# Will this change to a Trainium2 kernel pass its check?

The kernel runs 3 model parts in a row (tinyllama, hgrn, minicpm2) on the 8 cores of one Trainium2 chip. It is written with Tile and Bass and kept as a source tree under src/, which a build step joins into one file. The check builds it, runs it in the instruction-level simulator with the race detector on, and compares the outputs with a reference. The source before the change passes.

## The change

~~~diff
--- a/src/common/boxes.py
+++ b/src/common/boxes.py
@@ -27,9 +27,11 @@
         self.row_turn[c] += 1
         return box[:]
     def outputs(self):
+        flat = self.hidden(COUNT - 1)[0:BLOCK].rearrange("p r i t -> p (r i t)")
         n = CORES * 2 * P
-        flat = [self.hid[0:BLOCK, i * n : (i + 1) * n] for i in range(self.hid.shape[1] // n)]
-        return [x.rearrange("p (r f) -> p r f", r=CORES) for x in flat]
+        spare = self.wide[COUNT - 1][1 - self.turn[COUNT - 1] % 2]
+        places = [flat[:, i : i + n] for i in range(0, flat.shape[1], n)] + [spare[0:BLOCK].rearrange("p r j t -> p (r j t)")]
+        return [x.rearrange("p (r f) -> p r f", r=CORES) for x in places]
     def spare(self, c):
         n = CORES * 2
         return self.hid[:, n * STARTS[c] : n * (STARTS[c] + WIDTHS[c])].rearrange("p (r j t) -> p r j t", r=CORES, j=2)
--- a/src/minicpm2/ffn.py
+++ b/src/minicpm2/ffn.py
@@ -16,7 +16,7 @@
     return [
         Load(w_down, strips(w_down[:, 0 : HID_TILES - 1, :], rows(src[0:full, :]), 3) + strips(w_down[SKIP:P, HID_TILES - 1, :], src[full:HID, :], 3)),
     ]
-def run(kit):
+def run(kit, meanwhile):
     nc = kit.nc
     gate, up = kit.kept.pop("m_w_gu")
     x1 = kit.kept["m_x1"]
@@ -40,6 +40,7 @@
     nc.scalar.activation(act[:], both[:, 0], ACT.Silu)
     nc.vector.tensor_mul(hid[:], act[:], both[:, 1])
     down(kit, kit.kept.pop("m_w_down"), hid)
+    meanwhile()
 def down(kit, w_down, hid):
     nc = kit.nc
     last, got = kit.take("m_last"), kit.boxes.next(0, B, KT)
--- a/src/schedule.py
+++ b/src/schedule.py
@@ -38,8 +38,7 @@
         with tc.manual_schedule(engines={PE, POOL}):
             first_loads(kit)
             first_layer(kit)
-            second_layer(kit)
-            third_layer(kit)
+            third_layer(kit, second_layer(kit))
 def first_loads(kit):
     push = kit.stream.push
     push(t_embed.loads(kit))
@@ -97,25 +96,20 @@
     t_ffn.close(kit, 1)
     h_enter.send(kit, 1)
     h_enter.send_sums(kit, 1)
-    h_oproj.run(kit, 0)
     push(m_ffn.loads(kit) + m_qkv.loads(kit) + m_oproj.loads(kit), after=project(kit, 1))
-    behind = h_ffn.gate_up(kit, 0)
-    behind.held = True
-    up = behind.steps()
-    steps.run(up[:2])
-    h_oproj.run(kit, 1)
-    behind.held = False
-    behind.send()
-    steps.run(up[2:])
-    ahead = h_ffn.gate_up(kit, 1)
-    up = ahead.steps()
+    for c in range(COUNT):
+        h_oproj.run(kit, c)
+    behind, ahead = (h_ffn.gate_up(kit, c) for c in range(COUNT))
+    steps.run(behind.steps()[:2])
     m_setup.blanks(kit)
-    steps.run(up)
-    with kit.tc.issue_after(ahead.made.ins):
+    steps.run(ahead.steps())
+    steps.run(behind.steps()[2:])
+    with kit.tc.issue_after(behind.made.ins):
         m_qkv.double(kit)
-    for c in range(COUNT):
-        steps.run(h_ffn.down(kit, c).steps())
+    rest = h_ffn.down(kit, 0).steps()
+    steps.run(h_ffn.down(kit, 1).steps())
     m_qkv.enter(kit)
+    return rest
 def project(kit, c):
     groups = h_project.steps(kit, c)
     first = groups[0]()
@@ -123,16 +117,15 @@
     steps.run(groups[1:])
     h_oproj.send(kit, c, after=kept)
     return first
-def third_layer(kit):
+def third_layer(kit, rest):
     done = Outputs(kit)
-    toks = [done.turn(c, kit.kept["h_y"][c]) for c in range(COUNT)]
     outputs.store_kept(kit, 0, kit.outs[0])
     kit.stream.push(m_cache.value_loads(kit) + m_ffn.down_loads(kit), after=m_qkv.run(kit))
     m_attention.scores(kit)
     m_attention.mix(kit)
-    mark = m_oproj.run(kit, meanwhile=lambda: outputs.store_kept(kit, 1, kit.outs[0]))
+    mark = m_oproj.run(kit, meanwhile=lambda: steps.run(rest))
     for c in range(COUNT):
-        done.store(c, toks[c], kit.outs[1], after=mark)
-    m_ffn.run(kit)
+        done.store(c, done.turn(c, kit.kept["h_y"][c]), kit.outs[1], after=mark)
+    m_ffn.run(kit, meanwhile=lambda: outputs.store_kept(kit, 1, kit.outs[0]))
     m_close.run(kit)
 
~~~

## Review

The diff rewrites Boxes.outputs in src/common/boxes.py so that it places its pieces in hidden(COUNT - 1) and one box of self.wide[COUNT - 1]. This look reads the whole class: where do hid, wide, turn and hidden lie, and which boxes share bytes with the new places?

~~~text
$ cat -n src/common/boxes.py | sed -n '1,60p'
1	from src.common.arena import Buf, each
2	from src.common.chunks import BLOCK, COUNT, STARTS, T, TOKENS, WIDTHS
3	from src.common.types import BF16, CORES, P
4	HID_TILES = 4
5	PLAN = [
6	    *[b for i in range(2) for b in each(f"box{i}", (P, CORES, 2, T), BF16, "start", "end")],
7	    *[b for i in range(2) for b in each(f"row_box{i}", (CORES, 2, T), BF16, "start", "end")],
8	    Buf("hid_box", (P, CORES * HID_TILES * TOKENS), BF16, "start", "end"),
9	]
10	class Boxes:
11	    def __init__(self, arena):
12	        self.wide = [[arena.take(f"box{i}{c}") for i in range(2)] for c in range(COUNT)]
13	        self.rows = [[arena.take(f"row_box{i}{c}") for i in range(2)] for c in range(COUNT)]
14	        self.hid = arena.take("hid_box")
15	        self.turn, self.row_turn = [0] * COUNT, [0] * COUNT
16	    def all(self):
17	        pairs = [box for kind in (self.wide, self.rows) for pair in kind for box in pair]
18	        return [box[:] for box in (*pairs, self.hid)]
19	    def next(self, c, width=None, parts=2):
20	        box = self.wide[c][self.turn[c] % 2]
21	        self.turn[c] += 1
22	        width = width or WIDTHS[c]
23	        flat = box[:].rearrange("p r j t -> p (r j t)")
24	        return flat[:, 0 : CORES * parts * width].rearrange("p (r j t) -> p r j t", r=CORES, j=parts)
25	    def next_row(self, c):
26	        box = self.rows[c][self.row_turn[c] % 2]
27	        self.row_turn[c] += 1
28	        return box[:]
29	    def outputs(self):
30	        n = CORES * 2 * P
31	        flat = [self.hid[0:BLOCK, i * n : (i + 1) * n] for i in range(self.hid.shape[1] // n)]
32	        return [x.rearrange("p (r f) -> p r f", r=CORES) for x in flat]
33	    def spare(self, c):
34	        n = CORES * 2
35	        return self.hid[:, n * STARTS[c] : n * (STARTS[c] + WIDTHS[c])].rearrange("p (r j t) -> p r j t", r=CORES, j=2)
36	    def hidden(self, c):
37	        n = CORES * HID_TILES
38	        return self.hid[:, n * STARTS[c] : n * (STARTS[c] + WIDTHS[c])].rearrange("p (r i t) -> p r i t", r=CORES, i=HID_TILES)
~~~

Those lines show hidden(c) and spare(c) as slices of hid_box, and next(c) alternating two wide boxes by turn; sharing by time is not shown. The diff also reorders src/schedule.py. This look reads that file's layers: which steps stand before third_layer?

~~~text
$ cat -n src/schedule.py | sed -n '60,139p'
60	    loads = t_ffn.loads(kit)
61	    push(vectors(kit) + m_cache.key_loads(kit) + loads[:4])
62	    t_attention.start(kit)
63	    t_attention.scores(kit, 2)
64	    t_attention.scores(kit, 1)
65	    t_attention.mix(kit, 2)
66	    t_attention.scores(kit, 0)
67	    t_attention.mix(kit, 1)
68	    t_oproj.send(kit, 1)
69	    t_attention.mix(kit, 0)
70	    t_oproj.send(kit, 0)
71	    kit.vectors.finish()
72	    h_project.biases(kit)
73	    m_setup.matrices(kit)
74	    evac = Evac(kit.nc)
75	    m_cache.turn_keys(kit, evac, range(0, 6))
76	    for c in range(COUNT):
77	        t_oproj.run(kit, c)
78	    m_cache.turn_keys(kit, evac, range(6, 12))
79	    wave = t_ffn.gate_up(kit, 0).wave_steps(4)
80	    mark = wave[0]()
81	    push(loads[4:] + t_ffn.down_loads(kit) + h_project.loads(kit) + h_oproj.loads(kit) + h_ffn.loads(kit), after=mark)
82	    steps.run(wave[1:])
83	    t_ffn.down(kit, 0)
84	def second_layer(kit):
85	    push = kit.stream.push
86	    wave = t_ffn.gate_up(kit, 1).wave_steps(4)
87	    steps.run(wave[:1])
88	    h_enter.fold_gain(kit)
89	    steps.run(wave[1:3])
90	    t_ffn.close(kit, 0)
91	    h_enter.send(kit, 0)
92	    steps.run(wave[3:])
93	    push(h_ffn.down_loads(kit))
94	    h_enter.send_sums(kit, 0)
95	    t_ffn.down(kit, 1)
96	    project(kit, 0)
97	    t_ffn.close(kit, 1)
98	    h_enter.send(kit, 1)
99	    h_enter.send_sums(kit, 1)
100	    h_oproj.run(kit, 0)
101	    push(m_ffn.loads(kit) + m_qkv.loads(kit) + m_oproj.loads(kit), after=project(kit, 1))
102	    behind = h_ffn.gate_up(kit, 0)
103	    behind.held = True
104	    up = behind.steps()
105	    steps.run(up[:2])
106	    h_oproj.run(kit, 1)
107	    behind.held = False
108	    behind.send()
109	    steps.run(up[2:])
110	    ahead = h_ffn.gate_up(kit, 1)
111	    up = ahead.steps()
112	    m_setup.blanks(kit)
113	    steps.run(up)
114	    with kit.tc.issue_after(ahead.made.ins):
115	        m_qkv.double(kit)
116	    for c in range(COUNT):
117	        steps.run(h_ffn.down(kit, c).steps())
118	    m_qkv.enter(kit)
119	def project(kit, c):
120	    groups = h_project.steps(kit, c)
121	    first = groups[0]()
122	    kept = outputs.keep(kit, c, kit.kept["h_in"][c][0])
123	    steps.run(groups[1:])
124	    h_oproj.send(kit, c, after=kept)
125	    return first
126	def third_layer(kit):
127	    done = Outputs(kit)
128	    toks = [done.turn(c, kit.kept["h_y"][c]) for c in range(COUNT)]
129	    outputs.store_kept(kit, 0, kit.outs[0])
130	    kit.stream.push(m_cache.value_loads(kit) + m_ffn.down_loads(kit), after=m_qkv.run(kit))
131	    m_attention.scores(kit)
132	    m_attention.mix(kit)
133	    mark = m_oproj.run(kit, meanwhile=lambda: outputs.store_kept(kit, 1, kit.outs[0]))
134	    for c in range(COUNT):
135	        done.store(c, toks[c], kit.outs[1], after=mark)
136	    m_ffn.run(kit)
137	    m_close.run(kit)
~~~

The schedule lines show that h_ffn.down(kit, 0) ran before m_qkv.enter, and that done.turn stood ahead of m_qkv.run. After the change both come in or after m_oproj.run. This look lists the use of boxes across src/: who takes next, hidden, spare or outputs?

~~~text
$ grep -rnE 'boxes\.|\.hidden\(|next_row|Outputs\(|\.spare\(|hid_box' src
src/minicpm2/ffn.py:45:    last, got = kit.take("m_last"), kit.boxes.next(0, B, KT)
src/minicpm2/cache.py:9:    kit.kept["m_k_sb"] = keys = kit.boxes.hid[:, 0 : B * n].rearrange("p (b n) -> p b n", n=n)
src/minicpm2/cache.py:11:    return [Load(kit.boxes.hid, tuple((keys[:, i : i + step], src[:, i : i + step]) for i in range(0, B, step)))]
src/minicpm2/qkv.py:23:    x = kit.boxes.next(COUNT - 1, B)
src/minicpm2/oproj.py:10:    w, mix, part, got = kit.kept.pop("m_w_o"), kit.take("m_mix"), kit.take("m_part"), kit.boxes.next(0, B, KT)
src/schedule.py:33:    plan = [*consts.PLAN, *workspace.PLAN, *boxes.PLAN, *outputs.PLAN, *t_plan.PLAN, *h_plan.PLAN, *m_plan.PLAN]
src/schedule.py:36:        mail = boxes.Boxes(arena)
src/schedule.py:127:    done = Outputs(kit)
src/common/outputs.py:25:        self.kit, self.places = kit, kit.boxes.outputs()
src/common/boxes.py:8:    Buf("hid_box", (P, CORES * HID_TILES * TOKENS), BF16, "start", "end"),
src/common/boxes.py:14:        self.hid = arena.take("hid_box")
src/common/boxes.py:25:    def next_row(self, c):
src/common/glu.py:67:    kit.pipeline.run(name, groups, [P, 2, hid.shape[-1]], [hid, *w_down.tiles], kit.boxes.hid)
src/tinyllama/ffn.py:24:    part, got = kit.boxes.spare(c), kit.boxes.next(c)
src/tinyllama/oproj.py:15:    got = kit.boxes.next(c)
src/tinyllama/oproj.py:33:    gx_all, ss_all = kit.boxes.next(c), kit.boxes.next_row(c)
src/hgrn/enter.py:12:    y_all = kit.boxes.next(c)
src/hgrn/enter.py:18:    ss_all = kit.boxes.next_row(c)
src/hgrn/ffn.py:20:    return kit.boxes.hidden(c)
src/hgrn/oproj.py:13:    got = kit.boxes.next(c)[0:CT]
src/hgrn/oproj.py:28:    gx_all, ss_all = kit.boxes.next(c), kit.boxes.next_row(c)
~~~

That list shows m qkv taking boxes.next(COUNT - 1, B), m oproj and m ffn taking next(0, B, KT), and Outputs taking places from boxes.outputs(). This look reads src/common/outputs.py, where places are indexed: what does turn write, and what orders store?

~~~text
$ cat -n src/common/outputs.py | sed -n '1,70p'
1	from src.common.arena import Buf, each
2	from src.common.chunks import BLOCK, BLOCKS, H, STARTS, T
3	from src.common.types import BF16, CORES, P
4	PLAN = [
5	    *each("y_tok", (BLOCK, H, 2 * P), BF16, "h_ffn1", "m_close"),
6	    *each("y_keep", (P, CORES, 2, T), BF16, "h_project", "m_ffn"),
7	    Buf("y_all", (BLOCK, max(BLOCKS), CORES * 2 * P), BF16, "h_close", "m_close"),
8	]
9	def keep(kit, c, y_all):
10	    tile = kit.kept[f"y_keep{c}"] = kit.take(f"y_keep{c}")
11	    return kit.nc.scalar.copy(tile[:], y_all)
12	def store_kept(kit, c, out):
13	    nc, y, tok = kit.nc, kit.kept.pop(f"y_keep{c}"), kit.arena.again("y_all")
14	    for i in range(BLOCKS[c]):
15	        for lo in range(0, CORES, 4):
16	            ps = kit.bank("tr", [BLOCK, 8, P], dtype=BF16)
17	            for r in range(lo, lo + 4):
18	                for j in range(2):
19	                    nc.tensor.transpose(ps[:, 2 * (r - lo) + j, :], y[:, r, j, i * BLOCK : (i + 1) * BLOCK], kit.consts.ident[:])
20	            nc.scalar.copy(tok[:, i, lo * 2 * P : (lo + 4) * 2 * P], ps[:].rearrange("p k f -> p (k f)"))
21	        row = STARTS[c] + i * BLOCK
22	        nc.sync.dma_start(out=out[row : row + BLOCK, :], in_=tok[:, i, :])
23	class Outputs:
24	    def __init__(self, kit):
25	        self.kit, self.places = kit, kit.boxes.outputs()
26	    def turn(self, c, y):
27	        nc = self.kit.nc
28	        tok = self.kit.take(f"y_tok{c}")
29	        ps = self.kit.bank("tr", [BLOCK, BLOCKS[c], 2, P], dtype=BF16)
30	        for i in range(BLOCKS[c]):
31	            for j in range(2):
32	                nc.tensor.transpose(ps[:, i, j, :], y[:, j, i * BLOCK : (i + 1) * BLOCK], self.kit.consts.ident[:])
33	        nc.scalar.copy(tok[:], ps[:].rearrange("p i j f -> p i (j f)"))
34	        return tok
35	    def store(self, c, tok, out, after=None):
36	        owners = out.shape[-1] // (2 * P)
37	        for i in range(BLOCKS[c]):
38	            got, lo = self.places.pop(0), STARTS[c] + i * BLOCK
39	            self.kit.line.gather(got, tok[:, i, :], "R p f -> S p R f", after)
40	            done = self.kit.nc.sync.dma_start(out=out[lo : lo + BLOCK, :].rearrange("p (r f) -> p r f", r=owners), in_=got[:, 0:owners, :])
41	        return done
~~~

The same list shows src/hgrn/ffn.py line 20 handing out boxes.hidden(c); for c = COUNT - 1 outputs() now places pieces there. This look reads that file: do the gate and up steps fill hidden(c), and does down read it?

~~~text
$ cat -n src/hgrn/ffn.py | sed -n '1,70p'
1	from src.common import glu, norms
2	from src.common.stream import Load
3	from src.common.types import CORES, P
4	from src.common.weights import Weights, rows, zipped
5	from src.hgrn.config import D, HID_TILES, KT, OWN, OWNERS
6	def loads(kit):
7	    kit.kept["h_w_gu"] = pair = [Weights(kit, f"h_w_{name}", KT, 1) for name in ("gate", "up")]
8	    return zipped(*[w.loads((0, rows(kit.ins[f"hgrn_w_m{name}"]))) for w, name in zip(pair, ("gate", "up"))])
9	def down_loads(kit):
10	    tile = kit.take("h_w_down.0")
11	    kit.kept["h_w_down"] = Weights(kit, "h_w_down", CORES * len(HID_TILES), 1, [tile])
12	    return [Load(tile, ((tile[:], rows(kit.ins["hgrn_w_mdown"][:, kit.own_clipped(OWN, D)])),))]
13	def gate_up(kit, c):
14	    gx_all, ss_all = kit.kept["h_feed"][c]
15	    rstd, hid = kit.take(f"h_rstd{c}"), kit.take(f"h_hid{c}")
16	    factors = norms.Factors(kit, ss_all[0:OWNERS], f"h_rstd_col{c}", rstd, D)
17	    feed = [(k, gx_all[:, k // 2, k % 2, :]) for k in range(KT)]
18	    return glu.GateUp(kit, feed, kit.kept["h_w_gu"], HID_TILES, factors, hid, box(kit, c))
19	def box(kit, c):
20	    return kit.boxes.hidden(c)
21	def down(kit, c):
22	    y = kit.take(f"h_y{c}")
23	    kit.kept.setdefault("h_y", []).append(y)
24	    return glu.Down(kit, box(kit, c), kit.kept["h_w_down"], HID_TILES, kit.kept["h_x1"][c][:], y[:])
~~~

The two files show that store gathers from other cores into places, ordered by after, and that down(c) reads hidden(c). Open hazards: a remote write into hidden(1) or the chosen wide box while it is read, lifetimes of tiles used by the late down(0), and PE order. The grep's src/minicpm2/qkv.py line 23 takes a wide box: which one, and who reads it until when?

~~~text
$ cat -n src/minicpm2/qkv.py | sed -n '1,75p'
1	from src.common import norms
2	from src.common.chunks import COUNT, WIDTHS
3	from src.common.matmul import accumulate
4	from src.common.stream import Load
5	from src.common.types import ACT, P
6	from src.common.weights import rows
7	from src.minicpm2.config import B, D, E, G, KT, OWNERS, PAIRS, PAST, SCALE
8	Q, K = G * 2 * E, 2 * E
9	def loads(kit):
10	    kit.kept["m_w_once"] = once = kit.take("m_w_once")
11	    q, k, v = (rows(kit.ins[f"minicpm2_w_{name}"]) for name in "qkv")
12	    n = G * E
13	    return [Load(once, ((once[:, :, 0:n], q), (once[:, :, n : n + E], k), (once[:, :, n + E :], v)))]
14	def double(kit):
15	    once, w = kit.kept.pop("m_w_once"), kit.take("m_w_qkv")
16	    heads = once[:, :, 0 : (G + 1) * E].rearrange("p k (g e) -> p k g e", e=E)
17	    twice = w[:, :, 0 : Q + K].rearrange("p k (g d e) -> p k g d e", g=G + 1, d=2)
18	    for d in range(2):
19	        kit.nc.vector.tensor_copy(twice[:, :, :, d, :], heads)
20	    kit.nc.vector.tensor_copy(w[:, :, Q + K :], once[:, :, (G + 1) * E :])
21	    kit.kept["m_w_qkv"] = w
22	def enter(kit):
23	    x = kit.boxes.next(COUNT - 1, B)
24	    last = kit.take("m_x_own")
25	    kit.nc.vector.tensor_copy(last[:], kit.kept["h_y"][COUNT - 1][:, :, WIDTHS[-1] - B :])
26	    kit.line.gather(x, last[:])
27	    kit.kept["m_x"] = x[:, 0:OWNERS].rearrange("p r j t -> p (r j) t")
28	def run(kit):
29	    nc = kit.nc
30	    x, w = kit.kept["m_x"], kit.kept.pop("m_w_qkv")
31	    rot = kit.kept["m_mats"][0]
32	    sq, xg, rstd, col = (kit.take(f"m_{name}") for name in ("sq", "xg", "rstd", "rstd_col"))
33	    nc.vector.tensor_mul(xg[:], x, kit.vectors.cols_of("m_g_a", KT).unsqueeze(2).to_broadcast([P, KT, B]))
34	    nc.scalar.activation(sq[:], x, ACT.Square)
35	    sums = kit.bank("tr", [B, 1])
36	    first = accumulate(nc, sums[:], [(sq[:, k, :], kit.consts.ones_col[:]) for k in range(KT)])
37	    norms.finish(kit, col[:], sums[:], 1.0 / D)
38	    halves = kit.take("m_rstd_split")
39	    norms.split(kit, col[:], halves)
40	    ps = kit.bank("acc", [P, G + 1, B])
41	    for g in range(G + 1):
42	        accumulate(nc, ps[:, g, :], [(w[:, k, g * P : (g + 1) * P], xg[:, k, :]) for k in range(KT)])
43	    norms.spread(kit, halves, rstd[:])
44	    raw, turned = kit.take("m_raw"), kit.bank("acc", [P, G + 1, B])
45	    nc.vector.tensor_mul(raw[:], ps[:], rstd[:].unsqueeze(1).to_broadcast([P, G + 1, B]))
46	    nc.tensor.matmul(turned[:], rot[:], raw[:], start=True, stop=True)
47	    place(kit, turned)
48	    values(kit, xg, w, col)
49	    return first
50	def place(kit, turned):
51	    nc, qb, kT = kit.nc, kit.kept["m_qb"], kit.kept["m_kT"]
52	    slots = qb[:].rearrange("p (i s) -> p i s", s=2 * G * (PAIRS + 1))
53	    for half in range(2):
54	        part = slice(E * half, E * half + E)
55	        src = turned[part].rearrange("p g (i d) -> p d i g", d=2)[:, half]
56	        nc.vector.tensor_scalar_mul(slots[part, :, G * half : G * half + G], src[:, :, 0:G], SCALE)
57	        nc.vector.tensor_copy(kT[part, :, PAST], src[:, :, G])
58	def values(kit, xg, w, col):
59	    nc = kit.nc
60	    v_new, v_rep = kit.take("m_v_new"), kit.take("m_v_rep")
61	    ps = kit.bank("acc", [B, E])
62	    accumulate(nc, ps[:], [(xg[:, k, :], w[:, k, Q + K :]) for k in range(KT)])
63	    nc.scalar.mul(v_new[:], ps[:].unsqueeze(1).to_broadcast([B, 2, E]), col[:])
64	    rep = kit.bank("acc", [v_rep.shape[0], P])
65	    nc.tensor.matmul(rep[:], kit.kept["m_mats"][2][:], v_new[:], start=True, stop=True)
66	    nc.scalar.copy(v_rep[:], rep[:])
67	    kit.kept["m_v_rep"] = v_rep
~~~

The third_layer lines pass mark from m_oproj.run to done.store and pass meanwhile into it. This look reads src/minicpm2/oproj.py: which instruction is mark, what does it wait for, and where do the meanwhile steps stand between the send and the receipt?

~~~text
$ cat -n src/minicpm2/oproj.py | sed -n '1,50p'
1	from src.common.matmul import accumulate
2	from src.common.stream import whole
3	from src.common.types import ALU, CORES, P
4	from src.minicpm2.config import B, DEPTH, E, G, KT
5	def loads(kit):
6	    kit.kept["m_w_o"] = w = kit.take("m_w_o")
7	    return [whole(w, kit.ins["minicpm2_w_o"].rearrange("(g e) n -> e g n", e=E), 3)]
8	def run(kit, meanwhile):
9	    nc = kit.nc
10	    w, mix, part, got = kit.kept.pop("m_w_o"), kit.take("m_mix"), kit.take("m_part"), kit.boxes.next(0, B, KT)
11	    one = kit.bank("acc", [E, B * G])
12	    nc.tensor.matmul(one[:], kit.kept["m_mats"][1][:], kit.kept["m_halves"][:], start=True, stop=True)
13	    nc.vector.tensor_copy(mix[:].rearrange("e b g -> e (b g)"), one[:])
14	    ps = kit.bank("acc", [P, KT, B])
15	    for m in range(KT):
16	        accumulate(nc, ps[:, m, :], [(w[:, g, m * P : (m + 1) * P], mix[:, :, g]) for g in range(G)])
17	    nc.scalar.copy(part[:], ps[:])
18	    kit.line.gather(got, part[:])
19	    meanwhile()
20	    kit.kept["m_x1"] = x1 = kit.take("m_x1")
21	    return add_parts(kit, got, kit.kept["m_x"], x1[:])
22	def add_parts(kit, got, x, out):
23	    nc = kit.nc
24	    ps = kit.bank("acc", [P, KT, B])
25	    mark = accumulate(nc, ps[:].rearrange("p k b -> p (k b)"), [(kit.consts.ident[:], got[:, r].rearrange("p k b -> p (k b)")) for r in range(CORES)])
26	    nc.vector.scalar_tensor_tensor(out, ps[:], DEPTH, x, ALU.mult, ALU.add)
27	    return mark
~~~

The lines show mark is the PE accumulate of oproj line 25, while line 26 reads kept m_x on vector after it; enter at qkv line 23 raises turn before Outputs is built, so spare is the m_x box itself. Sizes decide whether a place is popped from it and overlaps. What are BLOCK, BLOCKS, COUNT, T, WIDTHS, B and OWNERS?

~~~text
$ grep -rnE '^\s*(BLOCKS?|COUNT|STARTS|WIDTHS|T|H|TOKENS|B|OWNERS|KT|OWN|D|CORES|P|CT|CORES, P|P, CORES|[A-Z_, ]+) = ' src
src/minicpm2/config.py:2:B = 24
src/minicpm2/config.py:3:PAIRS = 12
src/minicpm2/config.py:4:D = 1536
src/minicpm2/config.py:5:KT = 12
src/minicpm2/config.py:6:G = 3
src/minicpm2/config.py:7:E = 64
src/minicpm2/config.py:8:PAST = 640
src/minicpm2/config.py:9:POS_TILES = 5
src/minicpm2/config.py:10:HEADS = B * G
src/minicpm2/config.py:11:HID = 480
src/minicpm2/config.py:12:HID_TILES = 4
src/minicpm2/config.py:13:SCALE = 0.125
src/minicpm2/config.py:14:DEPTH = 0.194
src/minicpm2/config.py:15:OWNERS = 6
src/minicpm2/config.py:16:SHARDS = {
src/minicpm2/plan.py:5:ROW = PAST + 1
src/minicpm2/plan.py:6:QKV = G * 2 * E + 2 * E + E
src/minicpm2/plan.py:7:PLAN = [
src/minicpm2/ffn.py:7:STARTS = [*range(0, (HID_TILES - 1) * P, P), HID - P]
src/minicpm2/ffn.py:8:SKIP = (HID_TILES - 1) * P - STARTS[-1]
src/minicpm2/cache.py:4:LOADS = 4
src/minicpm2/qkv.py:8:Q, K = G * 2 * E, 2 * E
src/common/outputs.py:4:PLAN = [
src/common/arena.py:5:ALIGN = 64
src/common/arena.py:6:LIMIT = 212_736
src/common/arena.py:7:SMALL = 1024
src/common/arena.py:8:SEED = 7
src/common/banks.py:2:BANK_BYTES = 2048
src/common/banks.py:3:RINGS = {"acc": (0, 1, 2, 3, 4, 5), "wide": (0, 2, 4), "tr": (6, 7)}
src/common/stream.py:3:RING = 24
src/common/stream.py:4:SYNC = mybir.DependencyInfo(mybir.DependencyClass.Sync, mybir.DependencyReason.DATA)
src/common/epochs.py:1:ORDER = (
src/common/epochs.py:23:INDEX = {name: i for i, name in enumerate(ORDER)}
src/common/consts.py:4:MASKED = -1.0e30
src/common/consts.py:5:PLAN = [
src/common/chunks.py:1:TOKENS = 384
src/common/chunks.py:2:WIDTHS = (256, 128)
src/common/chunks.py:3:STARTS = (0, 256)
src/common/chunks.py:4:COUNT = len(WIDTHS)
src/common/chunks.py:5:WIDEST = max(WIDTHS)
(92 lines in all)
~~~

The earlier lines show done.store sending through kit.line.gather with after=mark, and enter and oproj using the same gather. Whether such a send waits for anything from the receiving core is not shown. This look finds its definition: which file holds gather?

~~~text
$ grep -rnE 'def gather|line = |class Line|class .*Line|def again|def take' src
src/common/kit.py:24:        self.pipeline = Pipeline(self.tc, self.banks)
src/common/kit.py:28:    def take(self, name):
src/common/arena.py:62:    def take(self, name):
src/common/arena.py:65:    def again(self, name):
src/common/arena.py:68:    def take_chunks(self, name, count):
src/common/banks.py:7:    def take(self, ring, shape, dtype=mybir.dt.float32):
src/common/exchange.py:8:class Line:
src/common/exchange.py:14:    def gather(self, dst, src, pattern=SPREAD, after=None):
src/common/workspace.py:12:    def take(self):
src/build.py:75:        module, there, line = self.names[name]
src/build.py:111:            line = self.text.split("\n")[n.lineno - 1].encode()
~~~

The chunks lines give WIDTHS (256, 128) and COUNT as two; B is 24 and OWNERS 6; BLOCK was cut off. gather is defined at src/common/exchange.py line 14. This look reads that class: does a send or its receipt wait for the peers' readers, or does only after order it?

~~~text
$ cat -n src/common/exchange.py | sed -n '1,60p'
1	from src.common.stream import SYNC
2	from src.common.types import CORES
3	CHIP = [list(range(CORES))]
4	MOVES = 48
5	SPREAD = "R p j t -> S p R j t"
6	DEAL = "R p S j t -> S p R j t"
7	ROWS = "R p d t -> S (R p) d t"
8	class Line:
9	    def __init__(self, tc, boxes):
10	        self.tc = tc
11	        with tc.collective(replica_groups=CHIP, shared_outs=boxes, sems=MOVES, stream="line") as self.cc:
12	            self.cc.wait_entry_barrier(synchronizes=boxes)
13	            self.free = list(self.cc.sems)
14	    def gather(self, dst, src, pattern=SPREAD, after=None):
15	        self._move(dst, src, after, repeat=pattern)
16	    def scatter(self, dst, src, pattern=DEAL):
17	        self._move(dst, src, None, rearrange=pattern)
18	    def _move(self, dst, src, after, **form):
19	        sem = self.free.pop(0)
20	        inc = self.cc.remote_dma_broadcast_einops(dst, src, remote_sem=sem, **form)
21	        if after is not None:
22	            self.tc.add_manual_dep(self.cc.last_trigger.ins, after.ins.name, SYNC, reason="leave the DMA engines to the others")
23	        self.cc.wait_inc(sem, inc, acquire=[dst])
~~~

Still open are the size of BLOCK and T, so whether the third piece is popped, and the lifetimes of the tiles that the late down(0) uses: the plan entries of h_w_down, h_y, h_x1, and the order of epochs. What do these definitions say?

~~~text
$ grep -rnE '^BLOCKS? =|^T = |^H = |^T, |^BLOCK, |T, H|"h_(w_down|y|x1|hid)|h_w_down\.|"h_ffn|"m_ffn|"m_oproj|"m_close|"m_w_down|"h_close|def each' src
src/minicpm2/plan.py:8:    Buf("m_v_sb", (P, B, POS_TILES * E), BF16, "h_close", "m_attend"),
src/minicpm2/plan.py:10:    Buf("m_w_once", (P, KT, (G + 2) * E), BF16, "h_ffn", "h_ffn1"),
src/minicpm2/plan.py:11:    Buf("m_w_qkv", (P, KT, QKV), BF16, "h_ffn1", "m_qkv"),
src/minicpm2/plan.py:12:    Buf("m_w_o", (E, G, D), BF16, "h_ffn", "m_mix"),
src/minicpm2/plan.py:13:    *weights.bufs("m_w_gate", KT, HID, 1, "h_mix", "m_ffn"),
src/minicpm2/plan.py:14:    *weights.bufs("m_w_up", KT, HID, 1, "h_mix", "m_ffn"),
src/minicpm2/plan.py:15:    Buf("m_w_down", (P, HID_TILES, D), BF16, "h_close", "m_ffn"),
src/minicpm2/plan.py:19:    Buf("m_qb", (P, (PAIRS + 1) * HEADS), BF16, "h_ffn1", "m_attend"),
src/minicpm2/plan.py:20:    Buf("m_x_own", (P, 2, B), BF16, "h_close", "m_qkv"),
src/minicpm2/plan.py:21:    Buf("m_sq", (P, KT, B), BF16, "m_qkv", "m_ffn"),
src/minicpm2/plan.py:33:    Buf("m_diag", (HEADS, 2, HEADS), BF16, "h_ffn1", "m_attend"),
src/minicpm2/plan.py:36:    Buf("m_part", (P, KT, B), BF16, "m_mix", "m_ffn"),
src/minicpm2/plan.py:37:    Buf("m_x1", (P, KT, B), F32, "m_mix", "m_close"),
src/minicpm2/plan.py:38:    Buf("m_gx", (P, KT, B), BF16, "m_ffn", "m_ffn"),
src/minicpm2/plan.py:39:    Buf("m_sq2", (P, KT, B), BF16, "m_ffn", "m_ffn"),
src/minicpm2/plan.py:40:    Buf("m_rstd2", (B, 1), F32, "m_ffn", "m_ffn"),
src/minicpm2/plan.py:41:    Buf("m_rstd2_split", (B, 2, 1), BF16, "m_ffn", "m_ffn"),
src/minicpm2/plan.py:42:    Buf("m_rstd_t", (P, B), F32, "m_ffn", "m_ffn"),
src/minicpm2/plan.py:43:    Buf("m_both", (P, 2, HID_TILES, B), F32, "m_ffn", "m_ffn"),
src/minicpm2/plan.py:44:    Buf("m_act", (P, HID_TILES, B), F32, "m_ffn", "m_ffn"),
src/minicpm2/plan.py:45:    Buf("m_hid", (P, HID_TILES, B), BF16, "m_ffn", "m_ffn"),
src/minicpm2/plan.py:46:    Buf("m_last", (P, KT, B), BF16, "m_ffn", "m_close"),
src/minicpm2/plan.py:47:    Buf("m_y", (P, KT, B), BF16, "m_close", "end"),
src/minicpm2/plan.py:48:    Buf("m_y_tok", (B, D), BF16, "m_close", "end"),
src/minicpm2/ffn.py:13:    w_down = kit.kept["m_w_down"] = kit.take("m_w_down")
src/minicpm2/ffn.py:42:    down(kit, kit.kept.pop("m_w_down"), hid)
src/minicpm2/qkv.py:25:    kit.nc.vector.tensor_copy(last[:], kit.kept["h_y"][COUNT - 1][:, :, WIDTHS[-1] - B :])
src/schedule.py:128:    toks = [done.turn(c, kit.kept["h_y"][c]) for c in range(COUNT)]
src/common/outputs.py:5:    *each("y_tok", (BLOCK, H, 2 * P), BF16, "h_ffn1", "m_close"),
src/common/outputs.py:6:    *each("y_keep", (P, CORES, 2, T), BF16, "h_project", "m_ffn"),
src/common/outputs.py:7:    Buf("y_all", (BLOCK, max(BLOCKS), CORES * 2 * P), BF16, "h_close", "m_close"),
src/common/arena.py:3:from src.common.chunks import BLOCK, COUNT, H, fill
src/common/arena.py:24:def each(name, shape, dtype, born, dies):
src/common/epochs.py:13:    "h_ffn",
src/common/epochs.py:14:    "h_ffn1",
src/common/epochs.py:15:    "h_close",
src/common/epochs.py:19:    "m_ffn",
src/common/epochs.py:20:    "m_close",
src/common/chunks.py:6:BLOCK = 128
src/common/chunks.py:7:BLOCKS = tuple(w // BLOCK for w in WIDTHS)
(63 lines in all)
~~~

The lines give BLOCK 128, so three pieces are popped, the third from the m_x box, and gather makes after a manual dependency of its trigger (exchange.py:22). Where T is resolved, and the h_ plan entries, were cut off. From those entries: until which epoch do h_w_down, h_y, h_x1 live, against the late down(0)?

~~~text
$ grep -rnE '(Buf|each|bufs|Bank)\("h_(w_down|w_|y|x1|hid)|^    "[mh]_|def fill|^T\b|^    [A-Z]+ = |return .*fill|fill\(' src
src/common/arena.py:25:    return [Buf(f"{name}{c}", fill(shape, c), dtype, born, dies) for c in range(COUNT)]
src/common/arena.py:28:    return out + [Buf(f"{name}{c}_split", fill((BLOCK, 2, H), c), mybir.dt.bfloat16, born, dies) for c in range(COUNT)]
src/common/epochs.py:11:    "h_project",
src/common/epochs.py:12:    "h_mix",
src/common/epochs.py:13:    "h_ffn",
src/common/epochs.py:14:    "h_ffn1",
src/common/epochs.py:15:    "h_close",
src/common/epochs.py:16:    "m_qkv",
src/common/epochs.py:17:    "m_attend",
src/common/epochs.py:18:    "m_mix",
src/common/epochs.py:19:    "m_ffn",
src/common/epochs.py:20:    "m_close",
src/common/chunks.py:8:T, H = "t", "h"
src/common/chunks.py:9:def fill(shape, c):
src/hgrn/plan.py:8:    *weights.bufs("h_w_yuf", KT, 3 * CH + PAD, 1, "t_attend", "h_mix"),
src/hgrn/plan.py:9:    Buf("h_w_o", (CT, 2 * CORES, OWN), BF16, "t_attend", "h_ffn"),
src/hgrn/plan.py:10:    *weights.bufs("h_w_gate", KT, HID, 1, "t_attend", "h_ffn1"),
src/hgrn/plan.py:11:    *weights.bufs("h_w_up", KT, HID, 1, "t_attend", "h_ffn1"),
src/hgrn/plan.py:12:    *weights.bufs("h_w_down", CORES * len(HID_TILES), OWN, 1, "t_wave3", "h_close"),
src/hgrn/plan.py:21:    *each("h_x1", (P, 2, T), F32, "h_mix", "h_close"),
src/hgrn/plan.py:27:    *each("h_hid", (P, len(HID_TILES), T), BF16, "h_ffn", "h_close"),
src/hgrn/plan.py:28:    *each("h_y", (P, 2, T), BF16, "h_ffn", "m_close"),
~~~

The last lines show h_w_down and h_x1 end at epoch h_close while down(0) now runs within m_oproj.run; whether a later tile lies on their bytes was not shown. T is a placeholder that fill receives with the chunk number. Does the run report the unguarded overwrite of the m_x box?

## Verdict

1. The change moves the places of the output pieces from hid_box at large to hidden(1) plus one wide box, and moves the steps of h_ffn.down(kit, 0) into m_oproj.run.
2. Piece count: BLOCK is 128 and WIDTHS is (256, 128), so three pieces are popped. hidden(1) has 8*4*128 = 4096 columns, two pieces of 8*2*128 = 2048; the third is the spare box.
3. Which box: m_qkv.enter (qkv.py:23) calls next(1, 24), which uses turn % 2 and then raises turn (boxes.py:20-21). Outputs is built afterwards, so 1 - turn % 2 names that same box, m_x.
4. Overlap: m_x covers columns 0 to 6*2*24 - 1 = 287; slots 0 and 1 of the piece cover 0 to 511, on 128 partitions.
5. Guard: store's gather has after=mark, the PE accumulate of oproj.py:25. A sender's mark shows that each peer sent its part (line 18). Line 26 of a peer reads m_x on vector after that send and after its own mark. Exchange.py:14-23 adds no wait for it, so a remote write can meet that read.
6. hidden(1): down(1) stands before enter and the part send, so mark likely covers its reads; hidden(0) is no longer a target.
7. Open: h_w_down and h_x1 end at h_close, yet down(0) reads them later; arena overlap was not read. The m_x race weighs most.

Forecast: data race.

## The check

~~~text
tile_stack_tinyllama_hgrn_minicpm2.py: 47 modules, 1573 lines
E   concourse.bass_interp.WorkerRaceCondition: Worker process crashed during simulation: 2 (exit code 1), 3 (exit code 1), 5 (exit code 1), 6 (exit code 1), 7 (exit code 1), 8 (exit code 1)
E   Worker 2 raised bass_rust.RaceCondition: Multi-core race on box01_102: prior op issued by core 0, current op issued by core 1 (detected on core 1)
E   READ(box01_102) without proper synchronization with prior op WRITE(box01_102) that updates collective_26_88 to 4, but this READ only waited on collective_26_88 >= 0.
E   Prior Instruction I-2981 :  PL RemoteDMABroadcastHostgenTriggerAnt wait:S[Activation_88]>=95 out=[dt.bfloat16@box01_102_set:[[2048, 128], [1, 2048]]] in=[dt.bfloat16@y_tok1_2976_set:[[256, 128], [1, 256]]] contiguous_bytes=512 remote_sem=151 remote_sem_name=collective_26_88 local_sem_update=SyncUpdate(sync_type='semaphore', id=184, ant_name='DMAHOSTGEN3_88', update_mode='sem-add-imm', update_value=16, update_reg=None) src_stride_d=0 src_stride_i=262144 src_stride_j=0 dst_stride_s=512 dst_stride_i=262144 dst_stride_j=0 dim_i=128 dim_j=1 dst_shared=False cce=0 cce_dtype=0 replica_group_size=8 port_peer_only=False  layer=timed_kernel
E   Current Instruction I-2962 : DVE TensorScalarPtr wait:S[PE_88]>=1630 out=[dt.float32@m_x1_2952_set:[[288, 128], [1, 288]]] in=[dt.float32@acc142_2953_set:[[288, 128], [1, 288]], 0.194, dt.bfloat16@box01_102_set:[[2048, 128], [1, 288]]] op0=AluOpType.mult reverse0=False op1=AluOpType.add reverse1=False apply_transpose=False is_tensor_scalar_addr=False is_scalar_tensor_tensor=True is_tensor_tensor_scan=False negate_second_output=False  update:S[DVE_88]++1 layer=timed_kernel
E   Prior WRITE AP: PhysicalAccessPattern(ap=[[2048, 128], [1, 256]], offset=0, dtype=dt.bfloat16, dynamic_ap_info=None, memref='box01_102', memsetref='box01_102_set', shape_register=None, bass_ap=None)
E   Current READ AP: PhysicalAccessPattern(ap=[[2048, 128], [1, 288]], offset=0, dtype=dt.bfloat16, dynamic_ap_info=None, memref='box01_102', memsetref='box01_102_set', shape_register=None, bass_ap=None)
E   Shadow view of prior WRITE:565
E   Shadow view of current READ:1796
E   Prior Instruction Traceback:
E     File "test_sim_stack_tinyllama_hgrn_minicpm2.py", line 1161, in test_tile_stack_tinyllama_hgrn_minicpm2
E       _rtest()
E     File "test_sim_stack_tinyllama_hgrn_minicpm2.py", line 867, in test_tile_stack_tinyllama_hgrn_minicpm2
E       _ret = tile_stack_tinyllama_hgrn_minicpm2_kernel(tc, ins, outs)
E     File "src/main.py:8, in tile_stack_tinyllama_hgrn_minicpm2_kernel
E       schedule__run(tc, ins, outs)
E     File "src/schedule.py:41, in schedule__run
E       schedule__third_layer(kit, schedule__second_layer(kit))
E     File "src/schedule.py:128, in schedule__third_layer
E       done.store(c, done.turn(c, kit.kept["h_y"][c]), kit.outs[1], after=mark)
E     File "src/common/outputs.py:39, in store
E       self.kit.line.gather(got, tok[:, i, :], "R p f -> S p R f", after)
E     File "src/common/exchange.py:15, in gather
E       self._move(dst, src, after, repeat=pattern)
E     File "src/common/exchange.py:20, in _move
E       inc = self.cc.remote_dma_broadcast_einops(dst, src, remote_sem=sem, **form)
E     File "concourse/tile.py", line 989, in remote_dma_broadcast_einops
E     File "concourse/bass.py", line 830, in remote_dma_broadcast_einops
E   Current Instruction Traceback:
E     File "test_sim_stack_tinyllama_hgrn_minicpm2.py", line 1161, in test_tile_stack_tinyllama_hgrn_minicpm2
E       _rtest()
E     File "test_sim_stack_tinyllama_hgrn_minicpm2.py", line 867, in test_tile_stack_tinyllama_hgrn_minicpm2
E       _ret = tile_stack_tinyllama_hgrn_minicpm2_kernel(tc, ins, outs)
E     File "src/main.py:8, in tile_stack_tinyllama_hgrn_minicpm2_kernel
E       schedule__run(tc, ins, outs)
E     File "src/schedule.py:41, in schedule__run
E       schedule__third_layer(kit, schedule__second_layer(kit))
E     File "src/schedule.py:126, in schedule__third_layer
...
E     File "src/minicpm2/oproj.py:26, in minicpm2_oproj__add_parts
E       nc.vector.scalar_tensor_tensor(out, ps[:], minicpm2_config__DEPTH, x, common_types__ALU.mult, common_types__ALU.add)
E   caused by RuntimeError: in instruction I-2962: OpDebugInfo(OpDebugInfoData { op_name: None, tensorizer_id: None, filename: Some("tile_stack_tinyllama_hgrn_minicpm2.py"), lineno: Some(939), bass_funcname: Some("minicpm2_oproj__add_parts"), kernel_name: Some("test_tile_stack_tinyllama_hgrn_minicpm2:timed_kernel"), 
E   (The other workers' errors are in this exception's `raised`, and on stderr.)
1 failed
~~~

## Finding the cause

The output shows a race on box01: core 0's gather of the third output piece wrote columns 0 to 255 while core 1's oproj line 26 read m_x, as columns 0 to 287. The other wide box of chunk 1 would be named by turn % 2. The grep showed src/hgrn/oproj.py line 28 as a next(c) user. What does its gx_all feed, and until when?

~~~text
$ cat -n src/hgrn/oproj.py | sed -n '1,50p'
1	from src.common import norms
2	from src.common.exchange import ROWS
3	from src.common.matmul import accumulate
4	from src.common.stream import Load
5	from src.common.types import ACT, ALU, CORES, P
6	from src.common.weights import rows
7	from src.hgrn.config import CT, D, OWN
8	def loads(kit):
9	    kit.kept["h_w_o"] = w = kit.take("h_w_o")
10	    src = kit.ins["hgrn_w_o"][:, kit.own_clipped(OWN, D)]
11	    return [Load(w, ((w[:], rows(src, CT)),))]
12	def send(kit, c, after):
13	    got = kit.boxes.next(c)[0:CT]
14	    kit.line.gather(got, kit.kept["h_mixT"][c][:], after=after)
15	    kit.kept.setdefault("h_mix_all", []).append(got)
16	def run(kit, c):
17	    nc = kit.nc
18	    w, mix, y = kit.kept["h_w_o"], kit.kept["h_mix_all"][c], kit.kept["t_y"][c]
19	    t = mix.shape[-1]
20	    ps = kit.bank("acc", [P, 2, t])
21	    x1, sq, gx, ss = (kit.take(f"h_{name}{c}") for name in ("x1", "sq", "gx", "ss"))
22	    for j in range(2):
23	        accumulate(nc, ps[:, j, :], [(w[:, 2 * r + i, j * P : (j + 1) * P], mix[:, r, i, :]) for r in range(CORES) for i in range(2)])
24	    for j in range(2):
25	        nc.vector.scalar_tensor_tensor(x1[:, j, :], ps[:, j, :], kit.vectors.col("h_b_o", j), y[:, j, :], ALU.add, ALU.add)
26	        nc.vector.tensor_scalar_mul(gx[:, j, :], x1[:, j, :], kit.vectors.col("h_g_m", j))
27	    nc.scalar.activation(sq[:], x1[:], ACT.Square)
28	    gx_all, ss_all = kit.boxes.next(c), kit.boxes.next_row(c)
29	    kit.line.gather(gx_all, gx[:])
30	    norms.square_sums(kit, [sq[:, j, :] for j in range(2)], ss[:])
31	    kit.line.gather(ss_all, ss[:], ROWS)
32	    kit.kept.setdefault("h_x1", []).append(x1)
33	    kit.kept.setdefault("h_feed", []).append((gx_all, ss_all))
~~~

src/hgrn/ffn.py line 18 hands gx_all to glu.GateUp as the feed. The earlier box fits if it has no reader later than the part send. This look reads src/common/glu.py: which engine reads the feed?

~~~text
$ cat -n src/common/glu.py | sed -n '1,80p'
1	from src.common import norms
2	from src.common.matmul import accumulate
3	from src.common.types import ACT, P
4	class GateUp:
5	    def __init__(self, kit, feed, weights, tiles, factors, hid, box=None):
6	        self.kit, self.feed, self.weights, self.tiles, self.factors, self.hid = kit, feed, weights, tiles, factors, hid
7	        self.box = box
8	        self.waiting, self.held = [], False
9	    def steps(self):
10	        return [lambda i=i: self.tile(i) for i in range(len(self.tiles))]
11	    def wave_steps(self, parts):
12	        return [*[lambda n=n: self.wave(n, parts) for n in range(parts)], self.settle]
13	    def wave(self, n, parts):
14	        nc, t = self.kit.nc, self.hid.shape[-1]
15	        if n == 0:
16	            self.banks = [self.kit.bank("acc", [P, 2, t]) for _ in self.tiles]
17	            self.factors.sums()
18	        lo, hi = len(self.feed) * n // parts, len(self.feed) * (n + 1) // parts
19	        done = []
20	        for ps, first in zip(self.banks, self.tiles):
21	            for at, (k, x) in enumerate(self.feed[lo:hi], lo):
22	                for half, w in enumerate(self.weights):
23	                    last = at == len(self.feed) - 1
24	                    done.append(nc.tensor.matmul(ps[:, half, :], w.at(k, first, P), x, start=at == half == 0, stop=last, skip_group_check=True))
25	        if n == 0:
26	            self.factors.spread()
27	        return done[0]
28	    def settle(self):
29	        late = None
30	        for i, ps in enumerate(self.banks):
31	            now = self.halves(i, ps)
32	            late and late()
33	            late = now
34	        late()
35	    def tile(self, i):
36	        nc, lo, t = self.kit.nc, self.tiles[i], self.hid.shape[-1]
37	        if i == 0:
38	            self.factors.sums()
39	        ps = self.kit.bank("acc", [P, 2, t])
40	        for half, w in enumerate(self.weights):
41	            done = accumulate(nc, ps[:, half, :], [(w.at(k, lo, P), x) for k, x in self.feed])
42	        if i == 0:
43	            self.factors.spread()
44	        self.halves(i, ps)()
45	        return done
46	    def send(self):
47	        while self.waiting:
48	            i = self.waiting.pop(0)
49	            self.kit.line.gather(self.box[:, :, i : i + 2, :], self.hid[:, i : i + 2, :])
50	    def halves(self, i, ps):
51	        nc, t = self.kit.nc, self.hid.shape[-1]
52	        both, act = self.kit.glu_work(t)
53	        nc.vector.tensor_mul(both[:], ps[:], self.factors.out[:].unsqueeze(1).to_broadcast([P, 2, t]))
54	        nc.scalar.activation(act[:], both[:, 0, :], ACT.Silu)
55	        def join():
56	            self.made = nc.vector.tensor_mul(self.hid[:, i, :], act[:], both[:, 1, :])
57	            if self.box is not None and i % 2:
58	                self.waiting.append(i - 1)
59	                self.held or self.send()
60	        return join
61	def parts(kit, name, hid, w_down, part):
62	    tiles = range(hid.shape[1])
63	    def group(s):
64	        cols = [(2 * s + j) * P for j in range(2)]
65	        return [(lambda bank, j=j: bank[:, j, :], [(w_down.at(i, col, P), hid[:, i, :]) for i in tiles]) for j, col in enumerate(cols)]
66	    groups = [(group(s), part[:, s]) for s in range(part.shape[1])]
67	    kit.pipeline.run(name, groups, [P, 2, hid.shape[-1]], [hid, *w_down.tiles], kit.boxes.hid)
68	def close(kit, got, x1, out):
69	    nc = kit.nc
70	    ps = kit.bank("tr", list(x1.shape))
71	    for r in range(got.shape[1]):
72	        nc.tensor.matmul(ps[:].rearrange("p j t -> p (j t)"), kit.consts.ident[:], got[:, r].rearrange("p j t -> p (j t)"), start=r == 0, stop=r == got.shape[1] - 1)
73	    return nc.vector.tensor_add(out, ps[:], x1)
74	class Down:
75	    def __init__(self, kit, box, w_down, tiles, x1, out):
76	        self.kit, self.box, self.w, self.tiles, self.x1, self.out = kit, box, w_down, tiles, x1, out
77	        self.arrived = {}
78	    def steps(self):
79	        pairs = range(0, len(self.tiles), 2)
80	        return [*[lambda i=i: self.pair(i) for i in pairs], self.leave]
~~~

Open from the review: down(0) reads h_w_down and h_x1 after their last epoch h_close. Arena.take is at src/common/arena.py line 62. This look reads the placing code there: may a tile born later share their bytes?

~~~text
$ cat -n src/common/arena.py | sed -n '1,80p'
1	from dataclasses import dataclass
2	from concourse import mybir
3	from src.common.chunks import BLOCK, COUNT, H, fill
4	from src.common.epochs import INDEX
5	ALIGN = 64
6	LIMIT = 212_736
7	SMALL = 1024
8	SEED = 7
9	@dataclass(frozen=True)
10	class Buf:
11	    name: str
12	    shape: tuple
13	    dtype: object
14	    born: str
15	    dies: str
16	    @property
17	    def bytes(self):
18	        n = mybir.dt.size(self.dtype)
19	        for extent in self.shape[1:]:
20	            n *= extent
21	        return -(-n // ALIGN) * ALIGN
22	    def meets(self, other):
23	        return INDEX[self.born] <= INDEX[other.dies] and INDEX[other.born] <= INDEX[self.dies]
24	def each(name, shape, dtype, born, dies):
25	    return [Buf(f"{name}{c}", fill(shape, c), dtype, born, dies) for c in range(COUNT)]
26	def split_col(name, born, dies):
27	    out = each(name, (BLOCK, H), mybir.dt.float32, born, dies)
28	    return out + [Buf(f"{name}{c}_split", fill((BLOCK, 2, H), c), mybir.dt.bfloat16, born, dies) for c in range(COUNT)]
29	def fit(order):
30	    at, top, placed = {}, 0, []
31	    for b in order:
32	        spot = 0
33	        for lo, hi in sorted((at[p.name], at[p.name] + p.bytes) for p in placed if p.meets(b)):
34	            if spot + b.bytes <= lo:
35	                break
36	            spot = max(spot, hi)
37	        at[b.name] = spot
38	        top = max(top, spot + b.bytes)
39	        placed.append(b)
40	    return at, top
41	def pack(bufs, rounds=600):
42	    order = sorted(bufs, key=lambda b: (b.bytes < SMALL, INDEX[b.born] - INDEX[b.dies], -b.bytes))
43	    large = sum(b.bytes >= SMALL for b in bufs)
44	    at, top = fit(order)
45	    seed = SEED
46	    for _ in range(rounds):
47	        if top <= LIMIT:
48	            break
49	        seed = (seed * 1103515245 + 12345) % 2**31
50	        i, j = seed // 7 % large, seed // 7919 % large
51	        trial = list(order)
52	        trial.insert(j, trial.pop(i))
53	        found = fit(trial)
54	        if found[1] <= top:
55	            order, (at, top) = trial, found
56	    assert top <= LIMIT, f"the plan needs {top} bytes a partition"
57	    return at
58	class Arena:
59	    def __init__(self, pool, bufs):
60	        self.pool, self.bufs, self.at = pool, {b.name: b for b in bufs}, pack(bufs)
61	        assert len(self.bufs) == len(bufs), "two buffers of one name"
62	    def take(self, name):
63	        b = self.bufs.pop(name)
64	        return self.pool.tile(list(b.shape), b.dtype, name=name, offset=self.at[name])
65	    def again(self, name):
66	        b = self.bufs[name]
67	        return self.pool.tile(list(b.shape), b.dtype, name=name, offset=self.at[name])
68	    def take_chunks(self, name, count):
69	        return [self.take(f"{name}{i}") for i in range(count)]
~~~

oproj lines 28 to 33 keep gx_all in h_feed; glu shows the feed read by PE matmuls; arena places tiles by declared epochs, and that race text names none of down(0)'s late reads. Is h_feed or h_mix_all, or a next box of chunk 1, read elsewhere in src/?

~~~text
$ grep -rnE 'h_feed|h_mix_all|h_in"|gx_all|"m_x"|y_all\b' src
src/minicpm2/qkv.py:27:    kit.kept["m_x"] = x[:, 0:OWNERS].rearrange("p r j t -> p (r j) t")
src/minicpm2/qkv.py:30:    x, w = kit.kept["m_x"], kit.kept.pop("m_w_qkv")
src/minicpm2/oproj.py:21:    return add_parts(kit, got, kit.kept["m_x"], x1[:])
src/schedule.py:116:    kept = outputs.keep(kit, c, kit.kept["h_in"][c][0])
src/common/outputs.py:7:    Buf("y_all", (BLOCK, max(BLOCKS), CORES * 2 * P), BF16, "h_close", "m_close"),
src/common/outputs.py:9:def keep(kit, c, y_all):
src/common/outputs.py:11:    return kit.nc.scalar.copy(tile[:], y_all)
src/common/outputs.py:13:    nc, y, tok = kit.nc, kit.kept.pop(f"y_keep{c}"), kit.arena.again("y_all")
src/tinyllama/ffn.py:17:    gx_all, ss_all = kit.kept["t_feed"][c]
src/tinyllama/ffn.py:20:    feed = [(2 * r + j, gx_all[:, r, j, :]) for r in range(CORES) for j in range(2)]
src/tinyllama/oproj.py:33:    gx_all, ss_all = kit.boxes.next(c), kit.boxes.next_row(c)
src/tinyllama/oproj.py:34:    kit.line.gather(gx_all, gx[:])
src/tinyllama/oproj.py:38:    kit.kept.setdefault("t_feed", []).append((gx_all, ss_all))
src/hgrn/project.py:16:    gy_all, ss_all = kit.kept["h_in"][c]
src/hgrn/project.py:23:        out += [lambda m=m, i=i: group(kit, m, i, gy_all, factors, banks) for i in (2, 1, 0)]
src/hgrn/project.py:26:def group(kit, m, i, gy_all, factors, banks):
src/hgrn/project.py:31:    done = accumulate(kit.nc, ps[:], [(w.at(k, i * CH + m * CT, P), gy_all[:, k // 2, k % 2, :]) for k in range(KT)])
src/hgrn/enter.py:12:    y_all = kit.boxes.next(c)
src/hgrn/enter.py:13:    kit.line.gather(y_all, y[:])
src/hgrn/enter.py:14:    kit.kept["h_ready"] = (y_all, sq)
src/hgrn/enter.py:16:    (y_all, sq), ss = kit.kept.pop("h_ready"), kit.take(f"h_ss0{c}")
src/hgrn/enter.py:20:    kit.kept.setdefault("h_in", []).append((y_all, ss_all))
src/hgrn/ffn.py:14:    gx_all, ss_all = kit.kept["h_feed"][c]
src/hgrn/ffn.py:17:    feed = [(k, gx_all[:, k // 2, k % 2, :]) for k in range(KT)]
src/hgrn/oproj.py:15:    kit.kept.setdefault("h_mix_all", []).append(got)
src/hgrn/oproj.py:18:    w, mix, y = kit.kept["h_w_o"], kit.kept["h_mix_all"][c], kit.kept["t_y"][c]
src/hgrn/oproj.py:28:    gx_all, ss_all = kit.boxes.next(c), kit.boxes.next_row(c)
src/hgrn/oproj.py:29:    kit.line.gather(gx_all, gx[:])
src/hgrn/oproj.py:33:    kit.kept.setdefault("h_feed", []).append((gx_all, ss_all))
~~~

The list shows h_feed[1] read at src/hgrn/ffn.py line 14 and m_x at qkv line 30 and oproj line 21; src/hgrn/oproj.py line 28 is the gx_all box, which precedes m_qkv.enter's box by one turn. Does naming that earlier box as the third place cure the race on box01?

The detector names box01: core 0's broadcast of the third output piece wrote columns 0 to 255 of core 1's box while core 1's oproj line 26 was due to read m_x, columns 0 to 287. m_qkv.enter takes wide[1][turn % 2] and raises turn; Outputs is built after that, so the changed line of boxes.outputs, with 1 - turn % 2, picks that very box. The trigger waits for mark, which shows that each peer sent its part, and the peer reads m_x after that send. With turn % 2 the place is the box of gx_all for chunk 1, read through h_feed by the gate and up matmuls of PE, which stand before oproj's matmuls, and part is copied from those before it is sent.

~~~diff
--- a/src/common/boxes.py
+++ b/src/common/boxes.py
@@ -29,7 +29,7 @@
     def outputs(self):
         flat = self.hidden(COUNT - 1)[0:BLOCK].rearrange("p r i t -> p (r i t)")
         n = CORES * 2 * P
-        spare = self.wide[COUNT - 1][1 - self.turn[COUNT - 1] % 2]
+        spare = self.wide[COUNT - 1][self.turn[COUNT - 1] % 2]
         places = [flat[:, i : i + n] for i in range(0, flat.shape[1], n)] + [spare[0:BLOCK].rearrange("p r j t -> p (r j t)")]
         return [x.rearrange("p (r f) -> p r f", r=CORES) for x in places]
     def spare(self, c):
~~~

The check likely passes: the third piece no longer lies on m_x, and every core has likely finished its reads of the earlier box before its part leaves. down(0)'s weights are read after their declared epoch, as in the first run.

~~~text
tile_stack_tinyllama_hgrn_minicpm2.py: 47 modules, 1573 lines
Relative error of output 0 in the simulator: 4.787e-03
Relative error of output 1 in the simulator: 6.377e-03
Relative error of output 2 in the simulator: 6.126e-03
1 passed
~~~

## Why

In src/common/boxes.py the changed outputs() takes wide[1][1 - turn % 2] after m_qkv.enter has raised turn, so the third output piece lands in the box that holds m_x. Its gather follows mark in src/minicpm2/oproj.py; mark needs every core's part, yet each core sends its part at line 18 and reads m_x at line 26. The first run's RaceCondition on box01 bears this out: core 0's broadcast wrote columns 0 to 255, and core 1's read of 288 columns had no wait for it. With only the index changed to turn % 2, chunk 1's gx_all box, the check passed. Output pieces sent after mark held in hid_box before the change, and in hidden(1) and the gx_all box at the end; the third failed in the box that cores still read after sending their parts.

Read before the verdict: src/common/boxes.py:1-60, src/schedule.py:60-139, src/common/outputs.py:1-70, src/hgrn/ffn.py:1-70, src/minicpm2/qkv.py:1-75, src/minicpm2/oproj.py:1-50, src/common/exchange.py:1-60.
